# Will this change to a Trainium2 kernel pass its check?

The kernel runs 3 model parts in a row (fastc, vitl, phimoe) on the 8 cores of one Trainium2 chip. It is written with Tile and Bass and kept as a source tree under src/, which a build step joins into one file. The check builds it, runs it in the instruction-level simulator with the race detector on, and compares the outputs with a reference. The source before the change passes.

## The change

~~~diff
--- a/src/common/norms.py
+++ b/src/common/norms.py
@@ -23,12 +23,20 @@
         return pool.did(nc.gpsimd.tensor_tensor(self.rstd[:, g : g + 1], self.mv[:, g, 1:2], m.const.half[:, 0:1], ALU.pow))
     def rows_of(self, g):
         return self.mv[self.p, g, 0:1], self.rstd[self.p, g : g + 1]
-    def apply(self, m, g, x, eps):
-        m.dve.wait(self.measure(m, g, eps))
+    def apply(self, m, g, x, eps, root=None):
+        m.dve.wait(root or self.measure(m, g, eps))
         return m.dve.did(m.nc.vector.tensor_scalar(self.xn[g][self.p, :], x, *self.rows_of(g), ALU.subtract, ALU.mult))
     def norm(self, m, g, x, eps, ready):
         self.part(m, g, 0, x, ready)
         return self.apply(m, g, x, eps)
+    def norm_both(self, m, made, eps):
+        x0, t = made[0]()
+        self.part(m, 0, 0, x0, t)
+        root = self.measure(m, 0, eps)
+        x1, t1 = made[1]()
+        first = self.apply(m, 0, x0, eps, root)
+        self.part(m, 1, 0, x1, t1)
+        return [first, self.apply(m, 1, x1, eps)]
     def own(self):
         return [self.stats, self.mv, self.rstd]
 def turn_rows(m, s, banks, xn=(None, None), warm=(0, 0, 0)):
@@ -45,6 +53,9 @@
             ticks[i] = m.pe.did(last)
     keep_warm(m, warm[-1])
     return ticks
+def in_turn(tiles, func=ACT.Identity):
+    half = tiles // 2
+    return [k for j in range(half) for k in (half + j, j)] if func == ACT.Identity else list(range(tiles))
 def turn(m, done, s, out, gain, bias, func=ACT.Identity, xn=(None, None), warm=(0, 0, 0)):
     banks = (6, 7)
     n, per, ticks = s.groups * s.rows, s.width // 256, []
@@ -60,7 +71,7 @@
                 t = m.nc.scalar.activation(out=out[:, k, :], in_=src, func=func, scale=gain(k), bias=bias(k))
             else:
                 t = m.nc.vector.tensor_scalar(out[:, k, :], src, gain(k), bias(k), ALU.mult, ALU.add)
-        ticks.append(line.did(t))
+            ticks.append(line.did(t))
         done.at(ticks[-1], m.arena.pairs[3])
     done.at(turned[1], m.arena.pairs[3], *s.xn)
     return ticks
--- a/src/fastc/conv.py
+++ b/src/fastc/conv.py
@@ -1,24 +1,28 @@
 from src.common.consts import add_row
 from src.common.engines import Banks, section
 from src.common.names import ACT, ALU
-from src.common.norms import turn
+from src.common.norms import in_turn, turn
 from src.common.warm import stay_warm
 from src.fastc.config import EPS, GROUPS, HALO, ROWS, TAPS, WINDOW
-def project(m, f, done, key, w, hT):
-    nc, pe, dve, out = m.nc, m.pe, m.dve, []
+def project(m, f, done, key, w, hT, order):
+    nc, pe, dve, made = m.nc, m.pe, m.dve, []
     for g in range(GROUPS):
         add_row(m, m.arena.bank(4 + g)[0:ROWS, :], *f.row(key), ROWS)
     for g in range(GROUPS):
         ps = m.arena.bank(4 + g)[0:ROWS, :]
-        for k in range(4):
-            pe.wait(hT[k // 2])
-            last = nc.tensor.matmul(ps, lhsT=f.hT[:, k, g * ROWS : (g + 1) * ROWS], rhs=w[:, k, :], start=False, stop=k == 3)
-        dve.wait(pe.did(last))
-        t = dve.did(nc.vector.tensor_tensor(f.x[:, g, :], ps, f.x[:, g, :], ALU.add))
-        out.append(f.norm.norm(m, g, f.x[:, g, :], EPS, t))
+        for n, k in enumerate(order):
+            pe.wait(hT[k])
+            last = nc.tensor.matmul(ps, lhsT=f.hT[:, k, g * ROWS : (g + 1) * ROWS], rhs=w[:, k, :], start=False, stop=n == 3)
+        made.append(pe.did(last))
+    def add(g):
+        dve.wait(made[g])
+        t = dve.did(nc.vector.tensor_tensor(f.x[:, g, :], m.arena.bank(4 + g)[0:ROWS, :], f.x[:, g, :], ALU.add))
         if key == "b_pw2":
             done.at(t, m.arena.pairs[2])
-            done.at(out[g], f.norm.xn[g])
+        return f.x[:, g, :], t
+    out = f.norm.norm_both(m, [lambda: add(0), lambda: add(1)], EPS)
+    for g in range(GROUPS if key == "b_pw2" else 0):
+        done.at(out[g], f.norm.xn[g])
     return out
 def turn_mix(m, f):
     nc, pe, act, dve = m.nc, m.pe, m.act, m.dve
@@ -31,7 +35,7 @@
                 t = nc.tensor.transpose(m.arena.bank16(6 + i)[:, c : c + ROWS], f.mix_got[:, g, k * 128 : (k + 1) * 128], m.const.ident[0:ROWS, 0:ROWS])
         line.wait(pe.did(t))
         out, src = f.hT[:, 2 * i : 2 * i + 2, :].rearrange("p k t -> p (k t)"), m.arena.bank16(6 + i)[:, 0 : 2 * WINDOW]
-        ticks.append(line.did(nc.scalar.copy(out=out, in_=src) if line is act else nc.vector.tensor_copy(out=out, in_=src)))
+        ticks += [line.did(nc.scalar.copy(out=out, in_=src) if line is act else nc.vector.tensor_copy(out=out, in_=src))] * 2
     return ticks
 def gated(m, f, hT):
     nc, pe, act, dve, pool = m.nc, m.pe, m.act, m.dve, m.pool
@@ -39,9 +43,9 @@
     for t in range(4):
         b = gates.take()
         ps = m.arena.bank(b)[:, 0:WINDOW]
-        for k in range(4):
-            pe.wait(hT[k // 2])
-            last = nc.tensor.matmul(ps, lhsT=f.pw1[:, k, 512 + t * 128 : 640 + t * 128], rhs=f.hT[:, k, :], start=k == 0, stop=k == 3)
+        for n, k in enumerate(in_turn(4)):
+            pe.wait(hT[k])
+            last = nc.tensor.matmul(ps, lhsT=f.pw1[:, k, 512 + t * 128 : 640 + t * 128], rhs=f.hT[:, k, :], start=n == 0, stop=n == 3)
         act.wait(pe.did(last))
         gate = act.did(nc.scalar.activation(out=f.gate[:, t, :], in_=ps, func=ACT.Tanh, scale=0.5, bias=f.cols("b_pw1", 4 + t)))
         gates.give(b, gate)
@@ -62,20 +66,21 @@
     with section(m, "conv") as done:
         for c in (slice(0, HALO), slice(HALO + WINDOW, 224)):
             zero = pool.did(nc.gpsimd.memset(f.u[:, :, c], 0.0))
-        xn = project(m, f, done, "b_o", f.wo, turn_mix(m, f))
+        xn = project(m, f, done, "b_o", f.wo, turn_mix(m, f), range(4))
         done.at(m.pe.now(), f.wo)
         hT = turn(m, done, s, f.hT, lambda k: f.cols("g_c", k), lambda k: f.cols("b_c", k), xn=xn, warm=(6, 7, 3))
         pe.wait(gated(m, f, hT), zero)
-        xn = []
+        conved = []
         for g in range(GROUPS):
             for t in range(4):
                 ps = m.arena.bank(4 + g)[:, t * 128 : t * 128 + 128]
                 for j in range(TAPS):
                     c = g * ROWS + j
                     last = nc.tensor.matmul(ps, lhsT=f.u[:, t, c : c + 128], rhs=f.diag[:, t, j, :], start=j == 0, stop=j == TAPS - 1)
-            xn.append(s.norm(m, g, m.arena.bank(4 + g)[0:ROWS, :], EPS, pe.did(last)))
+            conved.append((m.arena.bank(4 + g)[0:ROWS, :], pe.did(last)))
+        xn = s.norm_both(m, [lambda: conved[0], lambda: conved[1]], EPS)
         hT = turn(m, done, s, f.hT, lambda k: f.cols("g_dw", k), lambda k: f.cols("b_dw", k), ACT.Silu, xn=xn, warm=(0, 7, 3))
-        project(m, f, done, "b_pw2", f.pw2, hT)
+        project(m, f, done, "b_pw2", f.pw2, hT, range(4))
         stay_warm(m, 12)
         done.pe = [f.mix_got, m.const.ident, m.const.pick, f.rows, f.hT, f.pw1, f.u, f.diag, f.pw2, *m.arena.pairs[0:3]]
         done.act = [f.hT, f.gate, f.late.cols, m.arena.pairs[0]]
--- a/src/fastc/ffn.py
+++ b/src/fastc/ffn.py
@@ -1,7 +1,7 @@
 from src.common.consts import add_row
 from src.common.engines import Banks, section
 from src.common.names import ACT, ALU
-from src.common.norms import turn
+from src.common.norms import in_turn, turn
 from src.common.warm import stay_warm
 from src.fastc.config import GROUPS, HIDDEN, ROWS, WINDOW
 def ffn(m, f, x, tag, up, down, meanwhile, tail, warm, now=(0, 1)):
@@ -16,9 +16,9 @@
         for t in range(16):
             b = banks.take()
             ps, w, c = m.arena.bank(b)[:, 0:WINDOW], up[t * 128 // cols], t * 128 % cols
-            for k in range(4):
-                pe.wait(hT[k // 2])
-                last = nc.tensor.matmul(ps, lhsT=w[:, k, c : c + 128], rhs=f.hT[:, k, :], start=k == 0, stop=k == 3)
+            for n, k in enumerate(in_turn(4)):
+                pe.wait(hT[k])
+                last = nc.tensor.matmul(ps, lhsT=w[:, k, c : c + 128], rhs=f.hT[:, k, :], start=n == 0, stop=n == 3)
             act.wait(pe.did(last))
             hid.append(act.did(nc.scalar.activation(out=f.hid[:, t, :], in_=ps, func=ACT.Silu, bias=f.cols(f"b_{tag}up", t))))
             banks.give(b, hid[t])
--- a/src/fastc/qkv.py
+++ b/src/fastc/qkv.py
@@ -2,7 +2,7 @@
 from src.common.engines import section
 from src.common.exchange import swap
 from src.common.names import ACT, ALU
-from src.common.norms import turn
+from src.common.norms import in_turn, turn
 from src.fastc.config import HALO, OWN
 def queries_keys(m, f):
     nc, pe, act, dve, pool, s = m.nc, m.pe, m.act, m.dve, m.pool, f.norm
@@ -13,10 +13,10 @@
             ps = m.arena.bank(i % 2)[:, 0 : 2 * OWN]
             pe.wait(raw_in.get(i - 2))
             for a in range(2):
-                for k in range(4):
-                    pe.wait(hT[k // 2])
+                for n, k in enumerate(in_turn(4)):
+                    pe.wait(hT[k])
                     last = nc.tensor.matmul(ps[:, a * OWN : (a + 1) * OWN], lhsT=f.wqk[:, k, 2 * i + a, :, :].rearrange("p c e -> p (c e)"),
-                                            rhs=f.hT[:, k, HALO : HALO + OWN], start=k == 0, stop=k == 3)
+                                            rhs=f.hT[:, k, HALO : HALO + OWN], start=n == 0, stop=n == 3)
             act.wait(pe.did(last))
             for a in range(2):
                 raw_in[i] = act.did(nc.scalar.activation(out=f.raw[:, 2 * i + a, :], in_=ps[:, a * OWN : (a + 1) * OWN], func=ACT.Identity, bias=f.qk_bias(2 * i + a)))
--- a/src/fastc/start.py
+++ b/src/fastc/start.py
@@ -52,8 +52,8 @@
         keep_warm(m, 11)
         pe.did(nc.tensor.matmul(m.arena.bank(0)[:, 0:128], lhsT=m.const.ident[:, :], rhs=m.const.ident[:, :], start=True, stop=True))
         act.did(nc.scalar.activation(out=f.rinv[:, 0:1], in_=m.const.half[0:ROWS, 0:1], func=ACT.Silu))
-        for g in range(GROUPS):
-            done.at(f.norm.norm(m, g, f.xin[:, g, :], EPS, None), f.norm.xn[g])
+        for g, t in enumerate(f.norm.norm_both(m, [lambda g=g: (f.xin[:, g, :], None) for g in range(GROUPS)], EPS)):
+            done.at(t, f.norm.xn[g])
         done.pe = [m.const.ident, m.const.pick, m.arena.pairs[0]]
         done.act = [m.const.half, f.rinv]
         done.dve = [f.xin, *f.norm.own()]
@@ -68,11 +68,9 @@
         m.dve.wait(ticks[1])
     def emit(self):
         m, f, nc, dve = self.m, self.f, self.m.nc, self.m.dve
-        for k in range(2):
+        for k in range(4):
             for j in range(TAPS):
                 dve.did(nc.vector.tensor_scalar(f.diag[:, k, j, :], m.const.ident[:, :], f.taps("taps", 4 * j + k), None, ALU.mult))
-        for c, w in enumerate((f.wq, f.wk)):
-            dve.did(nc.vector.tensor_copy(out=f.wqk[:, :, :, c, :], in_=w[:, :, :].rearrange("p k (h c) -> p k h c", c=64)))
         zero = [dve.did(nc.vector.memset(t, 0.0)) for t in (f.rot[:, :], f.qT[:, :], f.kT[:, :])][-1]
         dve.wait(zero)
         dve.did(nc.vector.memset(f.kT[64:65, :], 1.0))
@@ -86,9 +84,8 @@
         for j in range(2):
             for g in range(2):
                 self.trig = act.did(nc.scalar.copy(out=f.trig[:, j, g, :, :], in_=f.angles[:, j, g, :].unsqueeze(1).to_broadcast([80, 4, 32])))
-        for k in (2, 3):
-            for j in range(TAPS):
-                act.did(nc.scalar.activation(out=f.diag[:, k, j, :], in_=m.const.ident[:, :], func=ACT.Identity, scale=f.taps("taps", 4 * j + k)))
+        for c, w in enumerate((f.wq, f.wk)):
+            act.did(nc.scalar.copy(out=f.wqk[:, :, :, c, :], in_=w[:, :, :].rearrange("p k (h c) -> p k h c", c=64)))
     def end(self):
         m, f, nc, pe, act = self.m, self.f, self.m.nc, self.m.pe, self.m.act
         t = f.late.turn(m, 0, line=act)
@@ -105,6 +102,6 @@
     def last(self, done):
         f, m = self.f, self.m
         done.pe += [f.early.rows, f.taps.rows, f.late.rows, f.trig]
-        done.act += [f.trig, f.angles, f.diag, f.taps.cols, m.const.ident, f.late.cols, f.trigT, m.arena.pairs[0]]
-        done.at(self.made, f.diag, f.taps.cols, m.const.ident, m.const.minus, f.wqk, f.wq, f.wk, f.rot, f.qT, f.kT, f.V)
+        done.act += [f.trig, f.angles, f.wqk, f.wq, f.wk, f.late.cols, f.trigT, m.arena.pairs[0]]
+        done.at(self.made, f.diag, f.taps.cols, m.const.ident, m.const.minus, f.rot, f.qT, f.kT, f.V)
 
--- a/src/vitl/mlp.py
+++ b/src/vitl/mlp.py
@@ -1,7 +1,7 @@
 from src.common.consts import add_row
 from src.common.engines import Banks, section
 from src.common.names import ACT, ALU
-from src.common.norms import turn, turn_rows
+from src.common.norms import in_turn, turn, turn_rows
 from src.phimoe.config import EPS as NEXT_EPS
 from src.vitl.config import EPS, SLOPE
 def turn_mix(m, v):
@@ -50,8 +50,8 @@
         for t in range(32):
             b = banks.take()
             ps = m.arena.bank(b)[:, 0:128]
-            for k in range(8):
-                last = nc.tensor.matmul(ps, lhsT=v.up[t // 8][:, k, t % 8 * 128 : t % 8 * 128 + 128], rhs=v.hT[:, k, :], start=k == 0, stop=k == 7)
+            for n, k in enumerate(in_turn(8)):
+                last = nc.tensor.matmul(ps, lhsT=v.up[t // 8][:, k, t % 8 * 128 : t % 8 * 128 + 128], rhs=v.hT[:, k, :], start=n == 0, stop=n == 7)
             act.wait(pe.did(last))
             if t % 8 == 7 and t < 24:
                 done.at(pe.now(), v.up[t // 8])
~~~

## Review

The diff makes turn in src/common/norms.py append one tick per tile and adds norm_both, which measures group 0 before the apply. Around the first hunk: what do part, measure, apply, turn_rows and turn do with stats, mv, rstd, ticks and turned at present?

~~~text
$ cat -n src/common/norms.py | sed -n '1,70p'
1	from src.common.names import ACT, ALU, BF16, F32
2	from src.common.warm import keep_warm
3	class Norm:
4	    def __init__(self, m, name, rows, groups, width, offset, first=0):
5	        self.rows, self.groups, self.width, self.p = rows, groups, width, slice(first, first + rows)
6	        self.parts = max(1, width // 512)
7	        at = m.arena.at
8	        self.stats = at(name + "_stats", [128, groups, self.parts, 6], F32, offset)
9	        offset += (groups * self.parts * 24 + 31) // 32 * 32
10	        self.mv = at(name + "_mv", [128, groups, 2], F32, offset)
11	        self.rstd = at(name + "_rstd", [128, groups], F32, offset + 32)
12	        self.xn = [at(f"{name}_xn{g}", [128, width], BF16, offset + 64 + 2 * width * g) for g in range(groups)]
13	    def clear(self, m):
14	        return m.pool.did(m.nc.gpsimd.memset(self.mv[:, :, :], 1.0))
15	    def part(self, m, g, c, x, ready):
16	        m.dve.wait(ready)
17	        self.last = m.dve.did(m.nc.vector.bn_stats(out=self.stats[self.p, g, c, :], in_=x))
18	    def measure(self, m, g, eps):
19	        nc, dve, pool, p = m.nc, m.dve, m.pool, self.p
20	        dve.wait(self.last)
21	        dve.wait(dve.did(nc.vector.bn_aggr(out=self.mv[p, g, :], in_=self.stats[p, g, :, :])))
22	        pool.wait(dve.did(nc.vector.tensor_scalar(self.mv[p, g, 1:2], self.mv[p, g, 1:2], eps, None, ALU.add)))
23	        return pool.did(nc.gpsimd.tensor_tensor(self.rstd[:, g : g + 1], self.mv[:, g, 1:2], m.const.half[:, 0:1], ALU.pow))
24	    def rows_of(self, g):
25	        return self.mv[self.p, g, 0:1], self.rstd[self.p, g : g + 1]
26	    def apply(self, m, g, x, eps):
27	        m.dve.wait(self.measure(m, g, eps))
28	        return m.dve.did(m.nc.vector.tensor_scalar(self.xn[g][self.p, :], x, *self.rows_of(g), ALU.subtract, ALU.mult))
29	    def norm(self, m, g, x, eps, ready):
30	        self.part(m, g, 0, x, ready)
31	        return self.apply(m, g, x, eps)
32	    def own(self):
33	        return [self.stats, self.mv, self.rstd]
34	def turn_rows(m, s, banks, xn=(None, None), warm=(0, 0, 0)):
35	    n, per, ticks = s.groups * s.rows, s.width // 256, {}
36	    assert per * n <= 1024
37	    for g in range(s.groups):
38	        keep_warm(m, warm[g])
39	        m.pe.wait(xn[g])
40	        for i, b in enumerate(banks):
41	            for j in range(per):
42	                k = i * per + j
43	                to = m.arena.bank16(b)[:, j * n + g * s.rows : j * n + (g + 1) * s.rows]
44	                last = m.nc.tensor.transpose(to, s.xn[g][s.p, k * 128 : (k + 1) * 128], m.const.ident[s.p, s.p])
45	            ticks[i] = m.pe.did(last)
46	    keep_warm(m, warm[-1])
47	    return ticks
48	def turn(m, done, s, out, gain, bias, func=ACT.Identity, xn=(None, None), warm=(0, 0, 0)):
49	    banks = (6, 7)
50	    n, per, ticks = s.groups * s.rows, s.width // 256, []
51	    turned = turn_rows(m, s, banks, xn, warm)
52	    for i, b in enumerate(banks):
53	        by_act = i == 0 or func != ACT.Identity
54	        line = m.act if by_act else m.dve
55	        line.wait(turned[i])
56	        for j in range(per):
57	            k = i * per + j
58	            src = m.arena.bank16(b)[:, j * n : (j + 1) * n]
59	            if by_act:
60	                t = m.nc.scalar.activation(out=out[:, k, :], in_=src, func=func, scale=gain(k), bias=bias(k))
61	            else:
62	                t = m.nc.vector.tensor_scalar(out[:, k, :], src, gain(k), bias(k), ALU.mult, ALU.add)
63	        ticks.append(line.did(t))
64	        done.at(ticks[-1], m.arena.pairs[3])
65	    done.at(turned[1], m.arena.pairs[3], *s.xn)
66	    return ticks
~~~

Lines 48-66 show turn returning two ticks, one per bank of (6, 7); the change makes it 2*per ticks, so a reader that still indexes by half would wait for too early a tile. Line 27 waits on the tick of measure. From turn and hT in the diff: which call sites of turn, ticks and hT exist in src, and which index them by half or by position?

~~~text
$ grep -rnE 'turn\(m, done|hT\[(k|0|1|-|i|n|c)|wait\(.*hT|ticks|, hT\b|hT = |turn_mix\(|norm_both|\.measure\(|\.apply\(|\.norm\(m' src
src/vitl/mlp.py:7:def turn_mix(m, v):
src/vitl/mlp.py:8:    nc, ticks = m.nc, []
src/vitl/mlp.py:15:        ticks.append(line.did(nc.scalar.copy(out=out, in_=ps) if line is m.act else nc.vector.tensor_copy(out=out, in_=ps)))
src/vitl/mlp.py:16:    return ticks
src/vitl/mlp.py:19:    mixT = turn_mix(m, v)
src/vitl/mlp.py:35:        xn = s.apply(m, 0, v.x[:, :], EPS)
src/vitl/mlp.py:40:        turn(m, done, s, v.hT, lambda k: v.cols("g_m", k), lambda k: v.cols("b_m", k), xn=(xn,), warm=(11, 3))
src/vitl/mlp.py:69:        turned = turn_rows(m, s, (6, 7), xn=(s.apply(m, 0, v.y1[s.p, :], NEXT_EPS),))
src/vitl/state.py:34:        self.hT = at("vl_hT", [128, 8, 128], BF16, HT)
src/common/engines.py:9:    def wait(self, *ticks):
src/common/engines.py:10:        for tick in ticks:
src/common/norms.py:27:        m.dve.wait(self.measure(m, g, eps))
src/common/norms.py:31:        return self.apply(m, g, x, eps)
src/common/norms.py:35:    n, per, ticks = s.groups * s.rows, s.width // 256, {}
src/common/norms.py:45:            ticks[i] = m.pe.did(last)
src/common/norms.py:47:    return ticks
src/common/norms.py:48:def turn(m, done, s, out, gain, bias, func=ACT.Identity, xn=(None, None), warm=(0, 0, 0)):
src/common/norms.py:50:    n, per, ticks = s.groups * s.rows, s.width // 256, []
src/common/norms.py:63:        ticks.append(line.did(t))
src/common/norms.py:64:        done.at(ticks[-1], m.arena.pairs[3])
src/common/norms.py:66:    return ticks
src/phimoe/state.py:24:        self.hT = place("ph_hT", [128, 2, 8, OWN], BF16)
src/phimoe/qkv.py:20:    hT = h.hT[:, :, :, :].rearrange("p c k t -> p (c k) t")
src/fastc/start.py:56:            done.at(f.norm.norm(m, g, f.xin[:, g, :], EPS, None), f.norm.xn[g])
src/fastc/start.py:66:        ticks = [c.turn(m, bank, scaled) for c, bank, scaled in ((f.early, 5, ()), (f.taps, 4, (("taps", 0, 36, 0.5),)))]
src/fastc/start.py:67:        m.act.wait(ticks[0])
src/fastc/start.py:68:        m.dve.wait(ticks[1])
src/fastc/final.py:12:        dve.wait(f.norm.measure(m, g, EPS))
src/fastc/final.py:16:        done.at(f.norm.norm(m, g, f.y0[g][:, :], NEXT_EPS, made), f.norm.xn[g], f.y0[g], *f.bc.values())
src/fastc/state.py:20:        self.hT = at("fc_hT", [128, 4, WINDOW], BF16, HT)
src/fastc/conv.py:7:def project(m, f, done, key, w, hT):
src/fastc/conv.py:14:            pe.wait(hT[k // 2])
src/fastc/conv.py:18:        out.append(f.norm.norm(m, g, f.x[:, g, :], EPS, t))
src/fastc/conv.py:23:def turn_mix(m, f):
src/fastc/conv.py:25:    ticks = []
src/fastc/conv.py:34:        ticks.append(line.did(nc.scalar.copy(out=out, in_=src) if line is act else nc.vector.tensor_copy(out=out, in_=src)))
src/fastc/conv.py:35:    return ticks
src/fastc/conv.py:36:def gated(m, f, hT):
src/fastc/conv.py:43:            pe.wait(hT[k // 2])
src/fastc/conv.py:65:        xn = project(m, f, done, "b_o", f.wo, turn_mix(m, f))
(50 lines in all)
~~~

The grep showed norms.py 63 as the maker of turn's ticks, half indexing at conv.py 14 and 43, and start.py 66-68 where ACT waits ticks[0] and DVE waits ticks[1] of early and taps; ten further lines were cut. The diff swaps the diag writes to DVE and the wqk copies to ACT in src/fastc/start.py. Which waits stand before those reads of wq, wk and taps.cols, and who releases the tiles?

~~~text
$ cat -n src/fastc/start.py | sed -n '30,107p'
30	def load_small(m, f, v, h):
31	    with section(m, "load_small") as done:
32	        hold(m, (f.mix_got,))
33	        in_out, q = m.tc.alloc_semaphore("in_out_rows"), m.nc.sync
34	        for k, t in f.bc.items():
35	            q.dma_start(out=t[:, :], in_=m.ins["fastc_" + k].unsqueeze(0).to_broadcast([ROWS, 512])).then_inc(in_out, 16)
36	        done.more[(in_out, 32)] = [*f.bc.values(), f.mix_got]
37	        v.load(m, done)
38	        h.load(m, done)
39	def start(m, f, stream):
40	    nc, pe, act, pool = m.nc, m.pe, m.act, m.pool
41	    with section(m, "zeros") as done:
42	        m.dve.did(nc.vector.memset(f.rows[:, :, :], 0.0))
43	        done.dve = [f.rows]
44	    with section(m, "first_loads") as done:
45	        load_first(m, f, done)
46	        load_rest(m, f, done, stream)
47	    with section(m, "constants") as done:
48	        f.norm.clear(m)
49	        m.const.make(m)
50	        done.pool = [*m.const.all(), f.norm.mv]
51	    with section(m, "first_norm") as done:
52	        keep_warm(m, 11)
53	        pe.did(nc.tensor.matmul(m.arena.bank(0)[:, 0:128], lhsT=m.const.ident[:, :], rhs=m.const.ident[:, :], start=True, stop=True))
54	        act.did(nc.scalar.activation(out=f.rinv[:, 0:1], in_=m.const.half[0:ROWS, 0:1], func=ACT.Silu))
55	        for g in range(GROUPS):
56	            done.at(f.norm.norm(m, g, f.xin[:, g, :], EPS, None), f.norm.xn[g])
57	        done.pe = [m.const.ident, m.const.pick, m.arena.pairs[0]]
58	        done.act = [m.const.half, f.rinv]
59	        done.dve = [f.xin, *f.norm.own()]
60	        done.pool = [m.const.half, f.norm.mv, f.norm.rstd]
61	class Meanwhile:
62	    def __init__(self, m, f):
63	        self.m, self.f = m, f
64	    def before(self):
65	        m, f = self.m, self.f
66	        ticks = [c.turn(m, bank, scaled) for c, bank, scaled in ((f.early, 5, ()), (f.taps, 4, (("taps", 0, 36, 0.5),)))]
67	        m.act.wait(ticks[0])
68	        m.dve.wait(ticks[1])
69	    def emit(self):
70	        m, f, nc, dve = self.m, self.f, self.m.nc, self.m.dve
71	        for k in range(2):
72	            for j in range(TAPS):
73	                dve.did(nc.vector.tensor_scalar(f.diag[:, k, j, :], m.const.ident[:, :], f.taps("taps", 4 * j + k), None, ALU.mult))
74	        for c, w in enumerate((f.wq, f.wk)):
75	            dve.did(nc.vector.tensor_copy(out=f.wqk[:, :, :, c, :], in_=w[:, :, :].rearrange("p k (h c) -> p k h c", c=64)))
76	        zero = [dve.did(nc.vector.memset(t, 0.0)) for t in (f.rot[:, :], f.qT[:, :], f.kT[:, :])][-1]
77	        dve.wait(zero)
78	        dve.did(nc.vector.memset(f.kT[64:65, :], 1.0))
79	        dve.did(nc.vector.memset(f.V[:, :, 64:65], 1.0))
80	        for a in (0, 64):
81	            dve.did(nc.vector.tensor_copy(out=f.rot[a : a + 32, a + 32 : a + 64], in_=m.const.ident[a : a + 32, a : a + 32]))
82	            dve.did(nc.vector.tensor_copy(out=f.rot[a + 32 : a + 64, a : a + 32], in_=m.const.minus[a + 32 : a + 64, a + 32 : a + 64]))
83	        self.made = dve.now()
84	    def later(self, tick):
85	        m, f, nc, act = self.m, self.f, self.m.nc, self.m.act
86	        for j in range(2):
87	            for g in range(2):
88	                self.trig = act.did(nc.scalar.copy(out=f.trig[:, j, g, :, :], in_=f.angles[:, j, g, :].unsqueeze(1).to_broadcast([80, 4, 32])))
89	        for k in (2, 3):
90	            for j in range(TAPS):
91	                act.did(nc.scalar.activation(out=f.diag[:, k, j, :], in_=m.const.ident[:, :], func=ACT.Identity, scale=f.taps("taps", 4 * j + k)))
92	    def end(self):
93	        m, f, nc, pe, act = self.m, self.f, self.m.nc, self.m.pe, self.m.act
94	        t = f.late.turn(m, 0, line=act)
95	        pe.wait(self.trig)
96	        for j in range(2):
97	            ps = m.arena.bank16(1)[:, j * OWN : (j + 1) * OWN]
98	            for g in range(2):
99	                last = nc.tensor.transpose(ps[:, g * 80 : g * 80 + 80], f.trig[:, j, g, :, :].rearrange("p c n -> p (c n)"), m.const.ident[0:80, 0:80])
100	        act.wait(t)
101	        act.did(nc.scalar.mul(f.late.cols[:, HALF : HALF + 4], f.late.cols[:, HALF : HALF + 4], 0.5))
102	        act.wait(pe.did(last))
103	        act.did(nc.scalar.copy(out=f.trigT[:, :, :].rearrange("p j t -> p (j t)"), in_=m.arena.bank16(1)[:, 0 : 2 * OWN]))
104	        pe.wait(act.now())
105	    def last(self, done):
106	        f, m = self.f, self.m
107	        done.pe += [f.early.rows, f.taps.rows, f.late.rows, f.trig]
~~~

Lines 66-68 order only early and taps; lines 73-75 and 88-91 show no wait of their own on the loads of wq and wk, and line 83 takes self.made from DVE, while the diff moves the wqk copies to ACT in later. Line.wait stands at src/common/engines.py line 9. How are ticks, now, sections and done.at built?

~~~text
$ cat -n src/common/engines.py | sed -n '1,75p'
1	from contextlib import contextmanager
2	class Line:
3	    def __init__(self, sem, engine):
4	        self.engine, self.sem, self.n, self.seen = engine, sem, 0, {}
5	    def did(self, ins):
6	        ins.then_inc(self.sem, 1)
7	        self.n += 1
8	        return self, self.n
9	    def wait(self, *ticks):
10	        for tick in ticks:
11	            if tick is None:
12	                continue
13	            line, n = tick
14	            if self.seen.get(line, 0) < n:
15	                self.engine.wait_ge(line.sem, n)
16	                self.seen[line] = n
17	    def now(self):
18	        return self, self.n
19	class Done:
20	    def __init__(self):
21	        self.pe, self.act, self.dve, self.pool, self.more = [], [], [], [], {}
22	    def at(self, tick, *tensors):
23	        line, n = tick
24	        self.more.setdefault((line.sem, n), []).extend(tensors)
25	@contextmanager
26	def section(m, name):
27	    lines = {"pe": m.pe, "act": m.act, "dve": m.dve, "pool": m.pool}
28	    for line in lines.values():
29	        line.n, line.seen = 0, {}
30	    done, table = Done(), {}
31	    with m.tc.tile_critical(name=name, done=table):
32	        yield done
33	        for key, line in lines.items():
34	            tensors = getattr(done, key)
35	            assert line.n > 0 or not tensors, (name, key)
36	            if line.n:
37	                table.setdefault((line.sem, line.n), []).extend(whole(t) for t in tensors)
38	        for key, tensors in done.more.items():
39	            table.setdefault(key, []).extend(whole(t) for t in tensors)
40	def whole(t):
41	    return t[(slice(None),) * len(t.shape)]
42	class Banks:
43	    def __init__(self, m, banks):
44	        self.m, self.banks, self.turn, self.free = m, banks, 0, {}
45	    def take(self):
46	        b = self.banks[self.turn % len(self.banks)]
47	        self.turn += 1
48	        self.m.pe.wait(self.free.get(b))
49	        return b
50	    def give(self, b, tick):
51	        self.free[b] = tick
~~~

Lines 9-18 keep each wait that is above the seen count of its line, and lines 36-39 release tiles at the section counts, so hazards to settle are: wqk written by ACT and read by PE, wq and wk released too soon, diag under DVE, and hT per tile. From the ffn hunk: where do before, emit, later, end and last run among the ffn orders?

~~~text
$ cat -n src/fastc/ffn.py | sed -n '1,56p'
1	from src.common.consts import add_row
2	from src.common.engines import Banks, section
3	from src.common.names import ACT, ALU
4	from src.common.norms import turn
5	from src.common.warm import stay_warm
6	from src.fastc.config import GROUPS, HIDDEN, ROWS, WINDOW
7	def ffn(m, f, x, tag, up, down, meanwhile, tail, warm, now=(0, 1)):
8	    nc, pe, act, dve, s = m.nc, m.pe, m.act, m.dve, f.norm
9	    cols, rows = HIDDEN // len(up), 16 // len(down)
10	    row, at = f.row("b_" + tag + "down")
11	    with section(m, "ffn_" + tag) as done:
12	        meanwhile.before()
13	        hT = turn(m, done, s, f.hT, lambda k: f.cols("g_" + tag, k), lambda k: f.cols("b_" + tag, k), warm=warm)
14	        meanwhile.emit()
15	        banks, hid = Banks(m, (0, 1, 2, 3)), []
16	        for t in range(16):
17	            b = banks.take()
18	            ps, w, c = m.arena.bank(b)[:, 0:WINDOW], up[t * 128 // cols], t * 128 % cols
19	            for k in range(4):
20	                pe.wait(hT[k // 2])
21	                last = nc.tensor.matmul(ps, lhsT=w[:, k, c : c + 128], rhs=f.hT[:, k, :], start=k == 0, stop=k == 3)
22	            act.wait(pe.did(last))
23	            hid.append(act.did(nc.scalar.activation(out=f.hid[:, t, :], in_=ps, func=ACT.Silu, bias=f.cols(f"b_{tag}up", t))))
24	            banks.give(b, hid[t])
25	        meanwhile.later(hid[1])
26	        for pair in m.arena.pairs[0:2]:
27	            done.at(pe.now(), pair)
28	            done.at(act.now(), pair)
29	        for g in range(GROUPS):
30	            ps = m.arena.bank(4 + g)[0:ROWS, :]
31	            add_row(m, ps, row, at, ROWS)
32	            for k in range(16):
33	                pe.wait(hid[k])
34	                last = nc.tensor.matmul(ps, lhsT=f.hid[:, k, g * ROWS : (g + 1) * ROWS], rhs=down[k // rows][:, k % rows, :], start=False, stop=k == 15)
35	            made = pe.did(last)
36	            if g in now:
37	                join(m, f, done, x, g, made, tail)
38	        meanwhile.end()
39	        stay_warm(m, 10)
40	        cols = (f.early if tag == "f1" else f.late).cols
41	        done.pe += [*up, *down, f.rows, m.const.ident, m.const.pick, f.hid, f.hT, m.arena.pairs[2]]
42	        done.act += [cols, f.hT, f.hid]
43	        done.dve += [f.x, *s.own(), f.hT, cols] + [x] * (x is not f.x)
44	        done.pool += [s.rstd, s.mv, m.const.half]
45	        meanwhile.last(done)
46	def join(m, f, done, x, g, made, tail):
47	    m.dve.wait(made)
48	    t = m.dve.did(m.nc.vector.scalar_tensor_tensor(f.x[:, g, :], m.arena.bank(4 + g)[0:ROWS, :], 0.5, x[:, g, :], ALU.mult, ALU.add))
49	    done.at(t, m.arena.pairs[2])
50	    tail(done, g, t)
51	def then_norm(m, f, eps):
52	    def tail(done, g, tick):
53	        done.at(f.norm.norm(m, g, f.x[:, g, :], eps, tick), f.norm.xn[g])
54	    return tail
~~~

ffn.py shows emit on DVE behind turn at line 14, later on ACT behind the 16 activations at line 25, and end at line 38, so the wqk copy moves behind hid and diag tiles 2 and 3 move before it. Line 20 of src/fastc/state.py places hT by offset. What bytes do diag, wqk, wq, wk and hid hold, and who else lies there?

~~~text
$ cat -n src/fastc/state.py | sed -n '1,80p'
1	from src.common.columns import Columns
2	from src.common.names import BF16, F32
3	from src.common.norms import Norm
4	from src.fastc.config import BCAST, BROW, COLS, DIAG, GROUPS, HALO, HT, MASK, MIX, NORM, OWN, ROWS, S, TAPS, TRIG, WINDOW, X
5	KEYS_EARLY = ["g_f1", "b_f1", "b_f1up"]
6	KEYS = ["g_a", "b_a", "g_c", "b_c", "b_pw1", "g_dw", "b_dw", "g_f2", "b_f2", "b_f2up"]
7	ROW_KEYS = ["b_f1down", "b_v", "b_o", "b_pw1", "b_pw2", "b_f2down"]
8	class Fastc:
9	    def __init__(self, m, stream):
10	        at, i = m.arena.at, m.ins
11	        v = lambda k: i["fastc_" + k]
12	        self.early = Columns(m, "fc_early", [(k, v(k)) for k in KEYS_EARLY], COLS)
13	        self.late = Columns(m, "fc", [(k, v(k)) for k in KEYS], COLS + 384, spare=8)
14	        self.taps = Columns(m, "fc_taps", [("taps", v("taps").rearrange("j f -> (j f)"))], COLS + 1024)
15	        self.rows = at("fc_rows", [128, 2, 512], BF16, BROW)
16	        self.row_at = {k: (32 * (j % 4), j // 4) for j, k in enumerate(ROW_KEYS)}
17	        self.bc = {k: at("fc_bc_" + k, [ROWS, 512], BF16, BCAST + 1024 * j) for j, k in enumerate(["g_out", "b_out"])}
18	        self.x = at("fc_x", [ROWS, GROUPS, 512], F32, X)
19	        self.norm = Norm(m, "fc_n", ROWS, GROUPS, 512, NORM)
20	        self.hT = at("fc_hT", [128, 4, WINDOW], BF16, HT)
21	        self.diag = at("fc_diag", [128, 4, TAPS, 128], BF16, DIAG)
22	        self.angles = at("fc_angles", [80, 2, 2, 32], BF16, BCAST + 3072)
23	        self.trig = at("fc_trig", [80, 2, 2, 4, 32], BF16, BCAST + 2048)
24	        self.trigT = at("fc_trigT", [128, 2, OWN], BF16, TRIG)
25	        self.rot = at("fc_rot", [128, 128], BF16, TRIG + 640)
26	        self.mask = at("fc_mask", [128, 2], F32, MASK)
27	        self.xin = at("fc_xin", [ROWS, GROUPS, 512], BF16, S)
28	        self.hid = at("fc_hid", [128, 16, WINDOW], BF16, S + 2048)
29	        self.raw = at("fc_raw", [128, 8, OWN], BF16, S)
30	        self.straight = at("fc_straight", [128, 2, 2 * OWN], BF16, S + 2560)
31	        self.turned = at("fc_turned", [128, 2, 2 * OWN], BF16, S + 3840)
32	        self.wqk = at("fc_wqk", [128, 4, 8, 2, 64], BF16, S + 8192)
33	        self.qk = at("fc_qk", [128, 8, OWN], BF16, S + 16384)
34	        self.va = at("fc_va", [128, 8, 64], BF16, S + 18944)
35	        self.vb = at("fc_vb", [32, 8, 64], BF16, S + 19968)
36	        self.qT = at("fc_qT", [128, HALO + 1280 + HALO], BF16, S + 20992)
37	        self.kT = at("fc_kT", [128, 1280], BF16, S + 23584)
38	        self.V = at("fc_V", [128, 10, 66], BF16, S + 26144)
39	        self.rest = at("fc_rest", [128, 2, 128], BF16, S + 27488)
40	        self.PT = [at(f"fc_PT{j}", [128, 10 * WINDOW + 48], BF16, S + 3456 * j) for j in range(2)]
41	        self.part = at("fc_part", [128, 10, 2], F32, S + 28000)
42	        self.top = at("fc_top", [128, 10], BF16, S + 28096)
43	        self.rinv = at("fc_rinv", [ROWS, 4], F32, S + 28128)
44	        self.mix_send = at("fc_mix_send", [ROWS, 8, GROUPS, 64], BF16, MIX)
45	        self.mix_got = at("fc_mix_got", [ROWS, GROUPS, 512], BF16, MIX + 2048)
46	        self.gate = at("fc_gate", [128, 4, WINDOW], F32, S)
47	        self.u = at("fc_u", [128, 4, 224], BF16, S + 2688)
48	        self.y0 = [at(f"fc_y0{j}", [ROWS, 512], BF16, S + 8192 + 1024 * j) for j in range(2)]
49	        self.cT = [at(f"fc_cT{j}", [128, 4, 80], BF16, MIX + 2112 + 640 * j) for j in range(2)]
50	        add = stream.add
51	        self.f1up = [add(f"f1up{j}", 0, 4096 * j, v("w_f1up")[:, 512 * j : 512 * j + 512]) for j in range(4)]
52	        self.f1down = [add(f"f1down{j}", 1, 4096 * j, v("w_f1down")[512 * j : 512 * j + 512, :]) for j in range(4)]
53	        self.wq, self.wk, self.wv, self.wo = (add("fc_w" + c, 2, 4096 * j, v("w_" + c)) for j, c in enumerate("qkvo"))
54	        self.pw1, self.pw2 = add("pw1", 3, 0, v("w_pw1")), add("pw2", 3, 8192, v("w_pw2"))
55	        self.f2up = [add(f"f2up{j}", 4, 8192 * j, v("w_f2up")[:, 1024 * j : 1024 * j + 1024]) for j in range(2)]
56	        self.f2down = [add("f2down", 5, 0, v("w_f2down"))]
57	    def cols(self, key, k=0):
58	        return (self.early if key in KEYS_EARLY else self.late)(key, k)
59	    def qk_bias(self, h):
60	        c = self.late.n - 8 + h
61	        return self.late.cols[:, c : c + 1]
62	    def row_in(self, key):
63	        p, c = self.row_at[key]
64	        return self.rows[p : p + 1, c, :]
65	    def row(self, key):
66	        p, c = self.row_at[key]
67	        return self.rows[:, c, :], p // 32
~~~

State lines 20-54 put hid at S + 2048, wqk at S + 8192, qk at S + 16384 and wq, wk in the stream, so where hid ends depends on WINDOW, not yet printed; diag lies at DIAG, also not printed. From the qkv hunk: which reads of hT and wqk on PE come after which waits, and does any reader rely on the old two-tick list?

~~~text
$ cat -n src/fastc/qkv.py | sed -n '1,75p'
1	from src.common.consts import add_row
2	from src.common.engines import section
3	from src.common.exchange import swap
4	from src.common.names import ACT, ALU
5	from src.common.norms import turn
6	from src.fastc.config import HALO, OWN
7	def queries_keys(m, f):
8	    nc, pe, act, dve, pool, s = m.nc, m.pe, m.act, m.dve, m.pool, f.norm
9	    with section(m, "queries_keys") as done:
10	        hT = turn(m, done, s, f.hT, lambda k: f.cols("g_a", k), lambda k: f.cols("b_a", k), warm=(0, 0, 3))
11	        straight, turned, raw_in, rot_in, sent = {}, {}, {}, {}, {}
12	        def project(i):
13	            ps = m.arena.bank(i % 2)[:, 0 : 2 * OWN]
14	            pe.wait(raw_in.get(i - 2))
15	            for a in range(2):
16	                for k in range(4):
17	                    pe.wait(hT[k // 2])
18	                    last = nc.tensor.matmul(ps[:, a * OWN : (a + 1) * OWN], lhsT=f.wqk[:, k, 2 * i + a, :, :].rearrange("p c e -> p (c e)"),
19	                                            rhs=f.hT[:, k, HALO : HALO + OWN], start=k == 0, stop=k == 3)
20	            act.wait(pe.did(last))
21	            for a in range(2):
22	                raw_in[i] = act.did(nc.scalar.activation(out=f.raw[:, 2 * i + a, :], in_=ps[:, a * OWN : (a + 1) * OWN], func=ACT.Identity, bias=f.qk_bias(2 * i + a)))
23	        def rotate(i):
24	            raw = f.raw[:, 2 * i : 2 * i + 2, :]
25	            ps = m.arena.bank(2 + i % 2)[:, 0 : 2 * OWN]
26	            pe.wait(raw_in[i], rot_in.get(i - 2))
27	            dve.wait(pe.did(nc.tensor.matmul(ps, lhsT=f.rot[:, :], rhs=raw, start=True, stop=True)))
28	            cos, sin = (f.trigT[:, c, :].unsqueeze(1).to_broadcast([128, 2, OWN]) for c in range(2))
29	            two = lambda t: t[:, i % 2, :].rearrange("p (a t) -> p a t", a=2)
30	            pool.wait(raw_in[i], sent.get(i - 2))
31	            straight[i] = pool.did(nc.gpsimd.tensor_tensor(two(f.straight), raw, cos, ALU.mult))
32	            dve.wait(sent.get(i - 2))
33	            rot_in[i] = dve.did(nc.vector.tensor_tensor(two(f.turned), ps.rearrange("p (a t) -> p a t", a=2), sin, ALU.mult))
34	            dve.wait(straight[i], rot_in[i])
35	            sent[i] = dve.did(nc.vector.tensor_tensor(f.qk[:, 2 * i : 2 * i + 2, :], two(f.straight), two(f.turned), ALU.add))
36	        project(0)
37	        project(1)
38	        for i in range(4):
39	            rotate(i)
40	            if i < 2:
41	                project(i + 2)
42	        done.pe = [m.const.ident, m.const.pick, f.hT, f.wqk, f.rot, f.raw, *m.arena.pairs[0:2]]
43	        done.act = [f.hT, f.raw, f.late.cols, m.arena.pairs[0]]
44	        done.dve = [f.hT, f.late.cols, f.trigT, f.straight, f.turned, f.qk, m.arena.pairs[1]]
45	        done.pool = [f.raw, f.straight, f.trigT]
46	def values(m, f):
47	    nc, pe, act = m.nc, m.pe, m.act
48	    with section(m, "values") as done:
49	        for to, first, n, bank in ((f.va, HALO, 128, 4), (f.vb, HALO + 128, 32, 5)):
50	            ps = m.arena.bank(bank)[0:n, :]
51	            add_row(m, ps, *f.row("b_v"), n)
52	            for k in range(4):
53	                last = nc.tensor.matmul(ps, lhsT=f.hT[:, k, first : first + n], rhs=f.wv[:, k, :], start=False, stop=k == 3)
54	            act.wait(pe.did(last))
55	            act.did(nc.scalar.copy(out=to[:, :, :].rearrange("p s c -> p (s c)"), in_=ps))
56	        act.did(nc.scalar.activation(out=f.rinv[:, 1:2], in_=m.const.half[0:84, 0:1], func=ACT.Exp))
57	        done.pe = [m.const.pick, f.rows, f.hT, f.wv, m.arena.pairs[2]]
58	        done.act = [f.va, f.vb, f.rinv, m.const.half, m.arena.pairs[2]]
59	def to_heads(f):
60	    return (swap(f.qT[0:64, HALO : HALO + 1280].rearrange("p (r t) -> p r t", t=OWN), f.qk[0:64, :, :], "R p S t -> S p R t"),
61	            swap(f.kT[0:64, :].rearrange("p (r t) -> p r t", t=OWN), f.qk[64:128, :, :], "R p S t -> S p R t"))
62	def values_to_heads(f):
63	    return (swap(f.V[:, 0:8, 0:64], f.va[:, :, :], "R p S c -> S p R c"),
64	            swap(f.V[:, 8:10, 0:64], f.vb[:, :, :], "R (j p) S c -> S (R p) j c", p=16))
~~~

qkv lines 16-19 wait for hT[k // 2] before the wqk product of each k, project(0) precedes the rest, and values reads hT with no tick, in a later section; no reader there indexes by half beyond line 17. The conv hunk reorders PE, DVE and bank use inside one section. From the conv hunks: how do gated, the taps and the releases order banks 4 to 7, xn and hT?

~~~text
$ cat -n src/fastc/conv.py | sed -n '8,87p'
8	    nc, pe, dve, out = m.nc, m.pe, m.dve, []
9	    for g in range(GROUPS):
10	        add_row(m, m.arena.bank(4 + g)[0:ROWS, :], *f.row(key), ROWS)
11	    for g in range(GROUPS):
12	        ps = m.arena.bank(4 + g)[0:ROWS, :]
13	        for k in range(4):
14	            pe.wait(hT[k // 2])
15	            last = nc.tensor.matmul(ps, lhsT=f.hT[:, k, g * ROWS : (g + 1) * ROWS], rhs=w[:, k, :], start=False, stop=k == 3)
16	        dve.wait(pe.did(last))
17	        t = dve.did(nc.vector.tensor_tensor(f.x[:, g, :], ps, f.x[:, g, :], ALU.add))
18	        out.append(f.norm.norm(m, g, f.x[:, g, :], EPS, t))
19	        if key == "b_pw2":
20	            done.at(t, m.arena.pairs[2])
21	            done.at(out[g], f.norm.xn[g])
22	    return out
23	def turn_mix(m, f):
24	    nc, pe, act, dve = m.nc, m.pe, m.act, m.dve
25	    ticks = []
26	    for i, line in enumerate((act, dve)):
27	        for j in range(2):
28	            for g in range(GROUPS):
29	                c = j * WINDOW + g * ROWS
30	                k = 2 * i + j
31	                t = nc.tensor.transpose(m.arena.bank16(6 + i)[:, c : c + ROWS], f.mix_got[:, g, k * 128 : (k + 1) * 128], m.const.ident[0:ROWS, 0:ROWS])
32	        line.wait(pe.did(t))
33	        out, src = f.hT[:, 2 * i : 2 * i + 2, :].rearrange("p k t -> p (k t)"), m.arena.bank16(6 + i)[:, 0 : 2 * WINDOW]
34	        ticks.append(line.did(nc.scalar.copy(out=out, in_=src) if line is act else nc.vector.tensor_copy(out=out, in_=src)))
35	    return ticks
36	def gated(m, f, hT):
37	    nc, pe, act, dve, pool = m.nc, m.pe, m.act, m.dve, m.pool
38	    gates, values, (rows, at) = Banks(m, (0, 1)), Banks(m, (2, 3)), f.row("b_pw1")
39	    for t in range(4):
40	        b = gates.take()
41	        ps = m.arena.bank(b)[:, 0:WINDOW]
42	        for k in range(4):
43	            pe.wait(hT[k // 2])
44	            last = nc.tensor.matmul(ps, lhsT=f.pw1[:, k, 512 + t * 128 : 640 + t * 128], rhs=f.hT[:, k, :], start=k == 0, stop=k == 3)
45	        act.wait(pe.did(last))
46	        gate = act.did(nc.scalar.activation(out=f.gate[:, t, :], in_=ps, func=ACT.Tanh, scale=0.5, bias=f.cols("b_pw1", 4 + t)))
47	        gates.give(b, gate)
48	        b = values.take()
49	        ps = m.arena.bank(b)[:, 0:WINDOW]
50	        nc.tensor.matmul(ps, lhsT=rows[:, t * 128 : t * 128 + 128], rhs=m.const.pick[:, at, 0:WINDOW], start=True, stop=False)
51	        for k in range(4):
52	            last = nc.tensor.matmul(ps, lhsT=f.pw1[:, k, t * 128 : t * 128 + 128], rhs=f.hT[:, k, :], start=False, stop=k == 3)
53	        dve.wait(pe.did(last), gate)
54	        made = dve.did(nc.vector.scalar_tensor_tensor(f.u[:, t, HALO : HALO + WINDOW], f.gate[:, t, :], 1.0, ps, ALU.add, ALU.mult))
55	        values.give(b, made)
56	    dve.wait(made)
57	    for side, c in ((0, HALO), (1, WINDOW)):
58	        made = dve.did(nc.vector.tensor_scalar(f.u[:, :, c : c + HALO], f.u[:, :, c : c + HALO], f.mask[:, side : side + 1], None, ALU.mult))
59	    return made
60	def conv(m, f):
61	    nc, pe, act, dve, pool, s = m.nc, m.pe, m.act, m.dve, m.pool, f.norm
62	    with section(m, "conv") as done:
63	        for c in (slice(0, HALO), slice(HALO + WINDOW, 224)):
64	            zero = pool.did(nc.gpsimd.memset(f.u[:, :, c], 0.0))
65	        xn = project(m, f, done, "b_o", f.wo, turn_mix(m, f))
66	        done.at(m.pe.now(), f.wo)
67	        hT = turn(m, done, s, f.hT, lambda k: f.cols("g_c", k), lambda k: f.cols("b_c", k), xn=xn, warm=(6, 7, 3))
68	        pe.wait(gated(m, f, hT), zero)
69	        xn = []
70	        for g in range(GROUPS):
71	            for t in range(4):
72	                ps = m.arena.bank(4 + g)[:, t * 128 : t * 128 + 128]
73	                for j in range(TAPS):
74	                    c = g * ROWS + j
75	                    last = nc.tensor.matmul(ps, lhsT=f.u[:, t, c : c + 128], rhs=f.diag[:, t, j, :], start=j == 0, stop=j == TAPS - 1)
76	            xn.append(s.norm(m, g, m.arena.bank(4 + g)[0:ROWS, :], EPS, pe.did(last)))
77	        hT = turn(m, done, s, f.hT, lambda k: f.cols("g_dw", k), lambda k: f.cols("b_dw", k), ACT.Silu, xn=xn, warm=(0, 7, 3))
78	        project(m, f, done, "b_pw2", f.pw2, hT)
79	        stay_warm(m, 12)
80	        done.pe = [f.mix_got, m.const.ident, m.const.pick, f.rows, f.hT, f.pw1, f.u, f.diag, f.pw2, *m.arena.pairs[0:3]]
81	        done.act = [f.hT, f.gate, f.late.cols, m.arena.pairs[0]]
82	        done.dve = [f.x, *s.own(), f.hT, f.late.cols, f.gate, f.u, f.mask, m.arena.pairs[1]]
83	        done.pool = [s.rstd, s.mv, m.const.half, f.u]
~~~

Norms.py line 39 shows PE waiting both xn ticks in turn_rows before banks 4 and 5 are rewritten, and conv.py lines 30-34 show that doubling each turn_mix tick keeps k // 2. Open: whether ACT is held for the loads of wq and wk, as lines 88-91 of start.py show no wait. What do the docs say of tile_critical's entry and its done table?

~~~text
$ grep -rnE 'tile_critical|done=' docs
(library or docs, not printed)
~~~

The grep pointed to docs/trainium-docs/programming-models/02-tile.md lines 118-160 on critical sections, the entry wait, done= and tiles left out; it did not yet show which engines wait for which tiles. The diff moves wqk, wq and wk to done.act and drops diag, taps.cols and ident from it. Which engines wait at the entry?

~~~text
$ cat -n docs/trainium-docs/programming-models/02-tile.md | sed -n '116,176p'
(library or docs, not printed)
~~~

The docs page, at 149-169, says that under done= Tile holds a body instruction until earlier work on the tensors it touches is over, and that code after the section which depends on how the body used a listed tile is held until the value given for that tile; order within the body is the kernel's. So ACT's load wait closes; shared bytes within ffn_f1 do not yet. From the config import at state.py line 4: do DIAG, wqk at S + 8192 or hid overlap another tile of the section?

~~~text
$ cat -n src/fastc/config.py | sed -n '1,60p'
1	TOKENS, WIDTH, HIDDEN, HEADS = 1280, 512, 2048, 8
2	OWN, HALO = 160, 4
3	ROWS, GROUPS = 84, 2
4	WINDOW = ROWS * GROUPS
5	EPS = 1e-5
6	TAPS = 9
7	HALF = 20
8	COLS, BROW, BCAST, X, MIX, NORM, HT, DIAG, TRIG, MASK, S = 2048, 4096, 6144, 9856, 13952, 18048, 20224, 21568, 30784, 32704, 32768
~~~

Config line 8 with state.py settles the bytes: hid ends at S + 2048 + 16*168*2 = S + 7424, below wqk at S + 8192, and diag ends at 21568 + 4*9*128*2 = 30784, which is TRIG. Open: readers of turn in the ten cut lines, and the mlp products without a wait after mlp.py line 40. Which calls of turn, hT indices and sections does src hold?

~~~text
$ grep -rnE 'turn\(m, done|hT\[[k0-9-]|section\(m' src
src/vitl/mlp.py:32:    with section(m, "vl_project") as done:
src/vitl/mlp.py:40:        turn(m, done, s, v.hT, lambda k: v.cols("g_m", k), lambda k: v.cols("b_m", k), xn=(xn,), warm=(11, 3))
src/vitl/mlp.py:47:    with section(m, "vl_mlp") as done:
src/vitl/state.py:51:        with section(m, "vl_load_late") as done:
src/vitl/fold.py:31:    with section(m, "fold_bias") as done:
src/vitl/enter.py:34:    with section(m, "vl_enter_0") as done:
src/vitl/enter.py:44:    with section(m, "vl_enter_1") as done:
src/vitl/attend.py:26:    with section(m, "vl_attend") as done:
src/common/engines.py:26:def section(m, name):
src/common/norms.py:48:def turn(m, done, s, out, gain, bias, func=ACT.Identity, xn=(None, None), warm=(0, 0, 0)):
src/phimoe/leave.py:7:    with section(m, "ph_leave") as done:
src/phimoe/prepare.py:22:    with section(m, "ph_prepare") as done:
src/phimoe/attend.py:55:    with section(m, "ph_attend") as done:
src/fastc/start.py:31:    with section(m, "load_small") as done:
src/fastc/start.py:41:    with section(m, "zeros") as done:
src/fastc/start.py:44:    with section(m, "first_loads") as done:
src/fastc/start.py:47:    with section(m, "constants") as done:
src/fastc/start.py:51:    with section(m, "first_norm") as done:
src/fastc/final.py:19:    with section(m, "turn_out") as done:
src/fastc/final.py:30:    with section(m, "second_group") as done:
src/fastc/conv.py:14:            pe.wait(hT[k // 2])
src/fastc/conv.py:43:            pe.wait(hT[k // 2])
src/fastc/conv.py:62:    with section(m, "conv") as done:
src/fastc/conv.py:67:        hT = turn(m, done, s, f.hT, lambda k: f.cols("g_c", k), lambda k: f.cols("b_c", k), xn=xn, warm=(6, 7, 3))
src/fastc/conv.py:77:        hT = turn(m, done, s, f.hT, lambda k: f.cols("g_dw", k), lambda k: f.cols("b_dw", k), ACT.Silu, xn=xn, warm=(0, 7, 3))
src/fastc/ffn.py:11:    with section(m, "ffn_" + tag) as done:
src/fastc/ffn.py:13:        hT = turn(m, done, s, f.hT, lambda k: f.cols("g_" + tag, k), lambda k: f.cols("b_" + tag, k), warm=warm)
src/fastc/ffn.py:20:                pe.wait(hT[k // 2])
src/fastc/attend.py:29:    with section(m, "fc_attend") as done:
src/fastc/qkv.py:9:    with section(m, "queries_keys") as done:
src/fastc/qkv.py:10:        hT = turn(m, done, s, f.hT, lambda k: f.cols("g_a", k), lambda k: f.cols("b_a", k), warm=(0, 0, 3))
src/fastc/qkv.py:17:                    pe.wait(hT[k // 2])
src/fastc/qkv.py:48:    with section(m, "values") as done:
~~~

The grep gave the list of calls of turn and of hT[k // 2] reads in src: conv.py 14 and 43, ffn.py 20 and qkv.py 17, which the diff changes together, and vl_mlp is its own section (mlp.py 47), so its hT waits come from Tile. Columns.turn and Tile's lowering were not opened. Does the check agree that the change passes?

## Verdict

1. The change makes turn return one tick per tile, doubles turn_mix's ticks, reorders products by in_turn, interleaves the norms and swaps the wqk copies to ACT and the diag writes to DVE.
2. hT: two ticks guarded halves before. The hT[k // 2] readers (conv.py 14, 43; ffn.py 20; qkv.py 17) now wait for hT[k]. Both orders visit each k, so the waitless value products (conv.py 51-52) stay covered. vl_mlp is a section of its own (mlp.py 47), ordered by Tile.
3. norm_both: measure(0) waits self.last before part(1) replaces it (norms.py 17-20). apply(0) waits the Pool tick, a tuple and so true (engines.py 8). Groups use separate columns of mv and rstd.
4. Banks 4 and 5: turn_rows makes PE wait both xn ticks (norms.py 39) before conv.py 75 or add_row rewrites them; for b_pw2, add releases pair 2 at both ticks.
5. diag: DVE waits the taps tick (start.py 68); made follows all diag writes. diag ends at 30784, where TRIG begins.
6. wqk, the heaviest risk: the section has done=, so Tile adds ACT's wait for the earlier loads of wq and wk (02-tile.md 153). Release moves from made to ACT's final count, which covers the copies. hid ends at S + 7424, below wqk at S + 8192.
7. Columns.turn and the lowering of the ACT copy were not read; both stay open but likely harmless. Outcome: passes.

Forecast: passes.

## The check

~~~text
tile_stack_fastc_vitl_phimoe.py: 35 modules, 1482 lines
Relative error of output 0 in the simulator: 3.694e-03
Relative error of output 1 in the simulator: 4.541e-03
Relative error of output 2 in the simulator: 5.404e-03
1 passed
~~~

## What the pass rests on

The check agreed: 1 passed, with relative errors of 3.694e-03, 4.541e-03 and 5.404e-03. The safety of the reordered products in fastc rests on the per-tile index of hT, since there turn, with ACT.Identity, writes tiles 0 and 1 on ACT and 2 and 3 on DVE (norms.py 52-62). In the changed conv.py, at which lines does gated wait, and does another DVE wait of PE stand before?

~~~text
$ cat -n src/fastc/conv.py | sed -n '7,75p'
7	def project(m, f, done, key, w, hT, order):
8	    nc, pe, dve, made = m.nc, m.pe, m.dve, []
9	    for g in range(GROUPS):
10	        add_row(m, m.arena.bank(4 + g)[0:ROWS, :], *f.row(key), ROWS)
11	    for g in range(GROUPS):
12	        ps = m.arena.bank(4 + g)[0:ROWS, :]
13	        for n, k in enumerate(order):
14	            pe.wait(hT[k])
15	            last = nc.tensor.matmul(ps, lhsT=f.hT[:, k, g * ROWS : (g + 1) * ROWS], rhs=w[:, k, :], start=False, stop=n == 3)
16	        made.append(pe.did(last))
17	    def add(g):
18	        dve.wait(made[g])
19	        t = dve.did(nc.vector.tensor_tensor(f.x[:, g, :], m.arena.bank(4 + g)[0:ROWS, :], f.x[:, g, :], ALU.add))
20	        if key == "b_pw2":
21	            done.at(t, m.arena.pairs[2])
22	        return f.x[:, g, :], t
23	    out = f.norm.norm_both(m, [lambda: add(0), lambda: add(1)], EPS)
24	    for g in range(GROUPS if key == "b_pw2" else 0):
25	        done.at(out[g], f.norm.xn[g])
26	    return out
27	def turn_mix(m, f):
28	    nc, pe, act, dve = m.nc, m.pe, m.act, m.dve
29	    ticks = []
30	    for i, line in enumerate((act, dve)):
31	        for j in range(2):
32	            for g in range(GROUPS):
33	                c = j * WINDOW + g * ROWS
34	                k = 2 * i + j
35	                t = nc.tensor.transpose(m.arena.bank16(6 + i)[:, c : c + ROWS], f.mix_got[:, g, k * 128 : (k + 1) * 128], m.const.ident[0:ROWS, 0:ROWS])
36	        line.wait(pe.did(t))
37	        out, src = f.hT[:, 2 * i : 2 * i + 2, :].rearrange("p k t -> p (k t)"), m.arena.bank16(6 + i)[:, 0 : 2 * WINDOW]
38	        ticks += [line.did(nc.scalar.copy(out=out, in_=src) if line is act else nc.vector.tensor_copy(out=out, in_=src))] * 2
39	    return ticks
40	def gated(m, f, hT):
41	    nc, pe, act, dve, pool = m.nc, m.pe, m.act, m.dve, m.pool
42	    gates, values, (rows, at) = Banks(m, (0, 1)), Banks(m, (2, 3)), f.row("b_pw1")
43	    for t in range(4):
44	        b = gates.take()
45	        ps = m.arena.bank(b)[:, 0:WINDOW]
46	        for n, k in enumerate(in_turn(4)):
47	            pe.wait(hT[k])
48	            last = nc.tensor.matmul(ps, lhsT=f.pw1[:, k, 512 + t * 128 : 640 + t * 128], rhs=f.hT[:, k, :], start=n == 0, stop=n == 3)
49	        act.wait(pe.did(last))
50	        gate = act.did(nc.scalar.activation(out=f.gate[:, t, :], in_=ps, func=ACT.Tanh, scale=0.5, bias=f.cols("b_pw1", 4 + t)))
51	        gates.give(b, gate)
52	        b = values.take()
53	        ps = m.arena.bank(b)[:, 0:WINDOW]
54	        nc.tensor.matmul(ps, lhsT=rows[:, t * 128 : t * 128 + 128], rhs=m.const.pick[:, at, 0:WINDOW], start=True, stop=False)
55	        for k in range(4):
56	            last = nc.tensor.matmul(ps, lhsT=f.pw1[:, k, t * 128 : t * 128 + 128], rhs=f.hT[:, k, :], start=False, stop=k == 3)
57	        dve.wait(pe.did(last), gate)
58	        made = dve.did(nc.vector.scalar_tensor_tensor(f.u[:, t, HALO : HALO + WINDOW], f.gate[:, t, :], 1.0, ps, ALU.add, ALU.mult))
59	        values.give(b, made)
60	    dve.wait(made)
61	    for side, c in ((0, HALO), (1, WINDOW)):
62	        made = dve.did(nc.vector.tensor_scalar(f.u[:, :, c : c + HALO], f.u[:, :, c : c + HALO], f.mask[:, side : side + 1], None, ALU.mult))
63	    return made
64	def conv(m, f):
65	    nc, pe, act, dve, pool, s = m.nc, m.pe, m.act, m.dve, m.pool, f.norm
66	    with section(m, "conv") as done:
67	        for c in (slice(0, HALO), slice(HALO + WINDOW, 224)):
68	            zero = pool.did(nc.gpsimd.memset(f.u[:, :, c], 0.0))
69	        xn = project(m, f, done, "b_o", f.wo, turn_mix(m, f), range(4))
70	        done.at(m.pe.now(), f.wo)
71	        hT = turn(m, done, s, f.hT, lambda k: f.cols("g_c", k), lambda k: f.cols("b_c", k), xn=xn, warm=(6, 7, 3))
72	        pe.wait(gated(m, f, hT), zero)
73	        conved = []
74	        for g in range(GROUPS):
75	            for t in range(4):
~~~

Line 47 of the changed conv.py is PE's wait for hT in gated; before it PE waits for DVE at line 14, on turn_mix's tick, and at xn in turn_rows; the DVE ticks of hT tiles 2 and 3 come after xn. If line 47 indexes by half again, PE waits ACT ticks 0 and 1. Does the run then report an unordered access to hT?

pe.wait(hT[k]) in gated, conv.py line 47, makes PE wait for the tick of the tile it reads. For gated, turn writes hT tiles 0 and 1 on ACT and tiles 2 and 3 on DVE. With the old hT[k // 2] on the new list of four, PE waits for the two ACT ticks, and no wait for the DVE ticks of tiles 2 and 3 stands before the first product, which reads tile 2. turn_mix wrote hT before, so no unwritten tile is read. The kernel should fail with a data race between PE and DVE on f.hT.

~~~diff
--- a/src/fastc/conv.py
+++ b/src/fastc/conv.py
@@ -44,7 +44,7 @@
         b = gates.take()
         ps = m.arena.bank(b)[:, 0:WINDOW]
         for n, k in enumerate(in_turn(4)):
-            pe.wait(hT[k])
+            pe.wait(hT[k // 2])
             last = nc.tensor.matmul(ps, lhsT=f.pw1[:, k, 512 + t * 128 : 640 + t * 128], rhs=f.hT[:, k, :], start=n == 0, stop=n == 3)
         act.wait(pe.did(last))
         gate = act.did(nc.scalar.activation(out=f.gate[:, t, :], in_=ps, func=ACT.Tanh, scale=0.5, bias=f.cols("b_pw1", 4 + t)))
~~~

Data race: the race detector should stop the run with RaceCondition on fc_hT in section conv, between PE's matmul read at conv.py line 48 and DVE's tensor_scalar write of tile 2 or 3 in turn.

~~~text
tile_stack_fastc_vitl_phimoe.py: 35 modules, 1482 lines
E   concourse.bass_interp.WorkerRaceCondition: Worker process crashed during simulation: 1 (exit code 1), 2 (exit code 1), 3 (exit code 1), 4 (exit code 1), 5 (exit code 1), 6 (exit code 1), 7 (exit code 1), 8 (exit code 1)
E   Worker 1 raised bass_rust.RaceCondition: Single-core race (core 0)
E   READ(timed_kernel/fc_hT_117) without proper synchronization with prior op WRITE(timed_kernel/fc_hT_117) which is DVE instruction #137, but this READ is only synchronized with DVE instructions through #136.
E   Prior Instruction I-1512 : DVE TensorScalarPtr wait:S[did_pe]>=127 out=[dt.bfloat16@timed_kernel/fc_hT_117_set+336:[[672, 128], [1, 168]]] in=[dt.bfloat16@banks67_set+1024:[[2048, 128], [1, 168]], dt.float32@timed_kernel/fc_cols_105_set+10:[[64, 128], [1, 1]], dt.float32@timed_kernel/fc_cols_105_set+14:[[64, 128], [1, 1]]] op0=AluOpType.mult reverse0=False op1=AluOpType.add reverse1=False apply_transpose=False is_tensor_scalar_addr=False is_scalar_tensor_tensor=False is_tensor_tensor_scan=False negate_second_output=False  update:S[did_dve]++1 layer=timed_kernel
E   Current Instruction I-1515 :  PE Matmult wait:S[in_pw1]>=16 out=[dt.float32@banks01_set:[[1024, 128], [1, 168]]] in=[dt.bfloat16@timed_kernel/fc_hT_117_set+336:[[672, 128], [1, 168]], dt.bfloat16@timed_kernel/pw1_162_set+2560:[[4096, 128], [1, 128]]] start_tensor_calc=True stop_tensor_calc=False tile_size=(128, 128) tile_position=(0, 0)  layer=timed_kernel
E   Prior WRITE AP: PhysicalAccessPattern(ap=[[672, 128], [1, 168]], offset=336, dtype=dt.bfloat16, dynamic_ap_info=None, memref='timed_kernel/fc_hT_117', memsetref='timed_kernel/fc_hT_117_set', shape_register=None, bass_ap=None)
E   Current READ AP: PhysicalAccessPattern(ap=[[672, 128], [1, 168]], offset=336, dtype=dt.bfloat16, dynamic_ap_info=None, memref='timed_kernel/fc_hT_117', memsetref='timed_kernel/fc_hT_117_set', shape_register=None, bass_ap=None)
E   Shadow view of prior WRITE:87
E   Shadow view of current READ:87
E   Prior Instruction Traceback:
E     File "test_sim_stack_fastc_vitl_phimoe.py", line 1161, in test_tile_stack_fastc_vitl_phimoe
E       _rtest()
E     File "test_sim_stack_fastc_vitl_phimoe.py", line 867, in test_tile_stack_fastc_vitl_phimoe
E       _ret = tile_stack_fastc_vitl_phimoe_kernel(tc, ins, outs)
E     File "src/main.py:12, in tile_stack_fastc_vitl_phimoe_kernel
E       schedule__run(common_machine__Machine(tc, ins, outs))
E     File "src/schedule.py:81, in schedule__run
E       schedule__fastc(m, f, v, h, stream)
E     File "src/schedule.py:39, in schedule__fastc
E       fastc_conv__conv(m, f)
E     File "src/fastc/conv.py:71, in fastc_conv__conv
E       hT = common_norms__turn(m, done, s, f.hT, lambda k: f.cols("g_c", k), lambda k: f.cols("b_c", k), xn=xn, warm=(6, 7, 3))
E     File "src/common/norms.py:73, in common_norms__turn
E       t = m.nc.vector.tensor_scalar(out[:, k, :], src, gain(k), bias(k), common_names__ALU.mult, common_names__ALU.add)
E   Current Instruction Traceback:
E     File "test_sim_stack_fastc_vitl_phimoe.py", line 1161, in test_tile_stack_fastc_vitl_phimoe
E       _rtest()
E     File "test_sim_stack_fastc_vitl_phimoe.py", line 867, in test_tile_stack_fastc_vitl_phimoe
E       _ret = tile_stack_fastc_vitl_phimoe_kernel(tc, ins, outs)
E     File "src/main.py:12, in tile_stack_fastc_vitl_phimoe_kernel
E       schedule__run(common_machine__Machine(tc, ins, outs))
E     File "src/schedule.py:81, in schedule__run
E       schedule__fastc(m, f, v, h, stream)
E     File "src/schedule.py:39, in schedule__fastc
E       fastc_conv__conv(m, f)
E     File "src/fastc/conv.py:72, in fastc_conv__conv
E       pe.wait(fastc_conv__gated(m, f, hT), zero)
E     File "src/fastc/conv.py:48, in fastc_conv__gated
E       last = nc.tensor.matmul(ps, lhsT=f.pw1[:, k, 512 + t * 128 : 640 + t * 128], rhs=f.hT[:, k, :], start=n == 0, stop=n == 3)
E   caused by RuntimeError: in instruction I-1515: OpDebugInfo(OpDebugInfoData { op_name: None, tensorizer_id: None, filename: Some("tile_stack_fastc_vitl_phimoe.py"), lineno: Some(331), bass_funcname: Some("fastc_conv__gated"), kernel_name: Some("test_tile_stack_fastc_vitl_phimoe:timed_kernel"), 
E   (The other workers' errors are in this exception's `raised`, and on stderr.)
1 failed
~~~

## Why

For gated, turn (src/common/norms.py) writes f.hT tiles 0 and 1 on ACT and tiles 2 and 3 on DVE, and now returns one tick per tile. PE waits for hT[k] before each gate product (src/fastc/conv.py), so the first, on tile 2, waits for DVE's write. With hT[k // 2] put back there alone, the run ended in RaceCondition: PE's read of fc_hT at offset 336, tile 2, was synchronized with DVE only through instruction #136, the write being #137. The runs do not isolate norm_both, the wqk copies on ACT or the diag writes on DVE. In the source before the change and in the passing version, gated's index fitted the tick list, by half or by tile; the run with the half index on the per-tile list raced.

Read before the verdict: src/common/norms.py:1-70, src/fastc/start.py:30-107, src/common/engines.py:1-75, src/fastc/ffn.py:1-56, src/fastc/state.py:1-80, src/fastc/qkv.py:1-75, src/fastc/conv.py:8-87, docs/trainium-docs/programming-models/02-tile.md:116-176, src/fastc/config.py:1-60.
